# Will this change to a Trainium2 kernel pass its check?

The kernel runs 3 model parts in a row (qwen306, citri, f5) on the 8 cores of one Trainium2 chip. It is written with Tile and Bass and kept as a source tree under src/, which a build step joins into one file. The check builds it, runs it in the instruction-level simulator with the race detector on, and compares the outputs with a reference. The source before the change passes.

## The change

~~~diff
--- a/src/citri/config.py
+++ b/src/citri/config.py
@@ -8,6 +8,6 @@
 POSITIONS = 640
 EPS = 1e-6
 AHEAD = (3, 7)
-WARM = {"halo": 7, "gelu": 8, "pool": (2, 4), "gate": (5, 6)}
+WARM = {"halo": 7, "gelu": 8, "pool": (2, 4), "gate": (0, 6)}
 EDGE = 52
 
--- a/src/citri/plan.py
+++ b/src/citri/plan.py
@@ -24,8 +24,8 @@
     "g16": (20928, [P, 6], BF16),
     "cx0": (51648, [P, 3, 88], BF16),
     "cx1": (52192, [P, 3, 88], BF16),
-    "cy0": (52736, [P, 3, 88], BF16),
-    "cy1": (22880, [P, 3, 88], BF16),
+    "cy0": (53760, [P, 3, 88], BF16),
+    "cy1": (54304, [P, 3, 88], BF16),
     "part": (20992, [P, 6], F32),
     "parts": (21024, [P, 8, 6], F32),
     "pool": (21216, [P, 6], F32),
--- a/src/schedule.py
+++ b/src/schedule.py
@@ -50,23 +50,23 @@
         halo.gather(k, x, 2)
 def citri(k):
     t, f = k.t, k.f
-    with exchange(k, t["parts"][:]) as x:
+    mod = (f["mod"][:].rearrange("p (r f) -> p r f", r=8), f["modS"][:], "R p f -> S p R f")
+    with exchange(k, t["parts"][:], mod[0], sems=2) as x:
         block(k, 0)
         sums(k, x)
+        x.all_gather(mod, sem=1)
     gate(k, 0, "fup3")
-    mod = (f["mod"][:].rearrange("p (r f) -> p r f", r=8), f["modS"][:], "R p f -> S p R f")
     entry = [(f["hA"][:].rearrange("p r k t -> p r (k t)"), f["hS"][:].rearrange("p k t -> p (k t)"), "R p f -> S p R f"), (f["rsA"][:], f["rsS"][:], "R p f -> S p R f")]
     y0 = qwen_output.rows(k, 64, 128)
-    with exchange(k, t["parts"][:], *(out for out, _, _ in (mod, *entry)), *(out[:, 1:] for out, _ in y0), sems=5) as x:
-        x.all_gather(mod, sem=1)
+    with exchange(k, t["parts"][:], *(out for out, _, _ in entry), *(out[:, 1:] for out, _ in y0), sems=4) as x:
         block(k, 1)
         sums(k, x)
-        x.to_zero(y0, sem=4)
+        x.to_zero(y0, sem=3)
         gate(k, 1, None, lambda s: setup.prepare(k, s), lambda s, i, ready: setup.mean(k, s, i, ready))
         f5_attention.centre(k)
-        x.gather_each(entry[0], sem=2)
+        x.gather_each(entry[0], sem=1)
         f5_attention.norm(k)
-        x.gather_each(entry[1], sem=3, wait=True)
+        x.gather_each(entry[1], sem=2, wait=True)
         citri_output.own_rows(k)
 def f5(k):
     f, rows = k.f, (citri_output.rows(k), qwen_output.rows(k, 0, 64))
~~~

## Review

The diff moves cy0 and cy1 in src/citri/plan.py, sets WARM gate to (0, 6), and moves the mod all_gather into the first exchange. Which bytes do the tiles around cy0 and cy1 occupy in the plan of citri?

~~~text
$ cat -n src/citri/plan.py | sed -n '1,70p'
1	from src.citri.config import EDGE
2	from src.common.arena import BF16, F32, P, WORK
3	TABLE = {
4	    "dg0": (53760, [P, 30, 128], BF16),
5	    "dg1": (61440, [P, 30, 128], BF16),
6	    "xc0": (4096, [P, 6, 96], BF16),
7	    **{f"y16{g}": (5248 + 576 * g, [P, 3, 96], BF16) for g in range(2)},
8	    "eS": (6400, [P, 2, EDGE], BF16),
9	    "eA": (49152, [P, 12, 2, EDGE], BF16),
10	    "pre0": (8576, [P, 4, 92], F32),
11	    "cen": (10784, [P, 6, 92], F32),
12	    "sq": (35328, [P, 6, 128], BF16),
13	    "pre1": (14112, [P, 4, 92], F32),
14	    "bias": (15616, [P, 12], F32),
15	    "mean": (15680, [P, 92], F32),
16	    "rstd": (10048, [P, 92], F32),
17	    "h": (70080, [P, 6, 94], BF16),
18	    "hid": (71264, [P, 12, 94], BF16),
19	    "yb": (16384, [P, 6, 92], F32),
20	    "x1": (18592, [P, 6, 92], F32),
21	    "lsb": (16064, [P, 2, 6], F32),
22	    "sums": (20800, [P, 12, 2], F32),
23	    "g1": (20896, [P, 6], F32),
24	    "g16": (20928, [P, 6], BF16),
25	    "cx0": (51648, [P, 3, 88], BF16),
26	    "cx1": (52192, [P, 3, 88], BF16),
27	    "cy0": (52736, [P, 3, 88], BF16),
28	    "cy1": (22880, [P, 3, 88], BF16),
29	    "part": (20992, [P, 6], F32),
30	    "parts": (21024, [P, 8, 6], F32),
31	    "pool": (21216, [P, 6], F32),
32	    "pool16": (21248, [P, 6], BF16),
33	    "z16": (21280, [P, 1], BF16),
34	    "gate": (21312, [P, 6], F32),
35	    "lsh": (21344, [P, 2, 6], F32),
36	    "rs": (21408, [P, 1], F32),
37	    "diag": (21440, [P, 92], F32),
38	    "y1T": (21824, [P, 6, 88], BF16),
39	}
40	IN_RING = {"y1all": (33024, [P, 8, 768], BF16)}
41	ELSEWHERE = {"cup12": WORK + 36864, "cdown10": WORK + 43008}
42	def loads(ins):
43	    def cut(k):
44	        return lambda t: t[:, 0:3072].rearrange("p (k n) -> p k n", k=k)
45	    def rows(w):
46	        return w.rearrange("(k p) n -> p k n", p=P)
47	    out = []
48	    for b in (0, 1):
49	        for j in range(3):
50	            out.append((f"cup{b}{j}", 3072, [(cut(6), rows(ins[f"citri_w_up{b}"][:, 512 * j : 512 * (j + 1)]))]))
51	        for j in range(3):
52	            out.append((f"cdown{b}{j}", 3072, [(cut(4), rows(ins[f"citri_w_down{b}"][512 * j : 512 * (j + 1), :]))]))
53	        out.append((f"cse{b}", 1344, [
54	            (lambda t: t[:, 0:576].rearrange("p (k n) -> p k n", k=6), rows(ins[f"citri_w_sq{b}"])),
55	            (lambda t: t[0:96, 576:1344], ins[f"citri_w_ex{b}"][:, :]),
56	        ]))
57	    return out
~~~

The plan puts dg0 at 53760 with 30 x 128 x 2 = 7680 bytes, to 61440, so the moved cy0 (53760) and cy1 (54304 + 528 = 54832) lie inside dg0. Following those names from the plan: which lines write and read dg0, dg1, cx, cy, mod, modS and WARM?

~~~text
$ grep -rnE '\bdg[01{]|"dg|c[xy]\{|"c[xy]|cy[01]|cx[01]|"mod|modS|WARM|"y1T|y1all' src
src/citri/mix.py:6:from src.citri.config import A_AT, AHEAD, B_AT, C, COLS, CT, EPS, HT, TAPS, WARM
src/citri/mix.py:13:        m = s.dve(k.nc.vector.tensor_scalar(out=k.t[f"dg{b}"][:, i, :], in0=k.consts.ident[:], scalar1=k.consts.col(f"taps{b}", i), scalar2=None, op0=ALU.mult))
src/citri/mix.py:14:    s.ends_at(m, k.t[f"dg{b}"], k.consts.cols[1], k.consts.ident)
src/citri/mix.py:22:    n, dg = COLS[b], k.t[f"dg{b}"]
src/citri/mix.py:43:    warm(k, s, WARM["halo"], 4)
src/citri/mix.py:56:    s.ends_at(done, t["dg0"], c.cols16)
src/citri/mix.py:63:            m = s.dve(nc.vector.scalar_tensor_tensor(out=t["cen"][:, i, 0:n], in0=bank[:, i % 3, :], scalar=t["g1"][:, i : i + 1], in1=t[f"cx{g}"][:, i % 3, :], op0=ALU.mult, op1=ALU.add))
src/citri/mix.py:68:    s.ends_at(m, t["cx0"], t["cx1"], k.arena.psum[0])
src/citri/mix.py:110:            warm(k, s, WARM["gelu"], 7)
src/citri/mix.py:114:            s.ends_at(ahead[1], t["dg1"], t["xc0"])
src/citri/mix.py:189:        m = who(copy(t[f"cx{g}"][:], three(k.arena.bank(AHEAD[g]), n)))
src/citri/mix.py:190:        s.ends_at(m, t[f"cx{g}"], k.arena.psum[AHEAD[g] // 2])
src/citri/config.py:11:WARM = {"halo": 7, "gelu": 8, "pool": (2, 4), "gate": (5, 6)}
src/citri/output.py:11:        turned = s.pe(turn_blocks(s, ar.bank16(6), [t["y1T"][:, i, :] for i in range(CT)]))
src/citri/output.py:17:        m = s.act(nc.scalar.copy(t["y1all"][0:88, 0], ar.bank16(6)[0:88, 0:768]))
src/citri/output.py:19:        s.ends_at(m, t["y1all"], ar.psum[3])
src/citri/output.py:20:        s.ends_at(turned, t["y1T"], c.ident)
src/citri/output.py:22:    y = k.t["y1all"]
src/citri/output.py:28:            nc.sync.dma_start(out=out[first : first + 8 * n, :].rearrange("(r t) d -> t r d", t=n), in_=t["y1all"][slot : slot + n])
src/citri/gate.py:6:from src.citri.config import AHEAD, COLS, CT, POSITIONS, WARM
src/citri/gate.py:15:        self.got.append(s.act(k.nc.scalar.copy(k.t[f"cy{g}"][:], three(k.arena.bank(AHEAD[g]), COLS[1]))))
src/citri/gate.py:20:        for name, first in (("cx", True), ("cy", False)):
src/citri/gate.py:28:            m = self.k.nc.tensor.matmul(self.acc, t["g16"][:, i : i + 1].to_broadcast([128, 128]), t[f"cy{i // 3}"][:, i % 3, :], start=False, stop=i == CT - 1)
src/citri/gate.py:29:        s.ends_at(s.pe(m), self.k.arena.psum[0], *(t[x] for x in ("cx0", "cx1", "cy0", "cy1", "g16", "dg1")), self.k.consts.ones)
src/citri/gate.py:43:        warm(k, s, WARM["pool"][b], 6)
src/citri/gate.py:62:        warm(k, s, WARM["gate"][b], 6)
src/citri/gate.py:69:                m = s.dve(nc.vector.scalar_tensor_tensor(out=t["y1T"][:, i, :], in0=yb[:, i, :], scalar=t["gate"][:, i : i + 1], in1=rest[:, i, :], op0=ALU.mult, op1=ALU.add))
src/citri/gate.py:71:            s.ends_at(m, t["y1T"], t["x1"], t["yb"], t["cen"])
src/citri/plan.py:4:    "dg0": (53760, [P, 30, 128], BF16),
src/citri/plan.py:5:    "dg1": (61440, [P, 30, 128], BF16),
src/citri/plan.py:25:    "cx0": (51648, [P, 3, 88], BF16),
src/citri/plan.py:26:    "cx1": (52192, [P, 3, 88], BF16),
src/citri/plan.py:27:    "cy0": (52736, [P, 3, 88], BF16),
src/citri/plan.py:28:    "cy1": (22880, [P, 3, 88], BF16),
src/citri/plan.py:38:    "y1T": (21824, [P, 6, 88], BF16),
src/citri/plan.py:40:IN_RING = {"y1all": (33024, [P, 8, 768], BF16)}
src/main.py:8:    spec |= {f"f5_w_{n}": (None, EIGHT) for n in ("q", "k", "v", "mod")}
src/main.py:9:    return spec | {f"f5_b_{n}": (EIGHT,) for n in ("q", "k", "v", "mod")}
src/schedule.py:57:    mod = (f["mod"][:].rearrange("p (r f) -> p r f", r=8), f["modS"][:], "R p f -> S p R f")
src/qwen306/config.py:10:WARM = 6
(82 lines in all)
~~~

dg0 is written in src/citri/mix.py line 13 and handed to ends_at at line 56; dg1 is handed to ends_at in gate.py line 29 and in mix.py line 114; cx is written at mix.py line 189 and handed to ends_at at line 190. What last reads dg0, and does ends_at order the next user of those bytes?

~~~text
$ cat -n src/citri/mix.py | sed -n '1,70p'
1	from concourse import mybir
2	from src.common.mm import blocks, chain, cols
3	from src.common.norm import rstd_diagonal, spread
4	from src.common.order import Section
5	from src.common.warm import warm
6	from src.citri.config import A_AT, AHEAD, B_AT, C, COLS, CT, EPS, HT, TAPS, WARM
7	from src.citri.halo import blank_outside, own_columns
8	from src.f5 import setup as f5
9	ALU, ACT, AX = mybir.AluOpType, mybir.ActivationFunctionType, mybir.AxisListType
10	BACK = 1024.0 / C
11	def diagonals(k, s, b, part):
12	    for i in range(10 * part, 10 * part + 10):
13	        m = s.dve(k.nc.vector.tensor_scalar(out=k.t[f"dg{b}"][:, i, :], in0=k.consts.ident[:], scalar1=k.consts.col(f"taps{b}", i), scalar2=None, op0=ALU.mult))
14	    s.ends_at(m, k.t[f"dg{b}"], k.consts.cols[1], k.consts.ident)
15	def sums(k, x):
16	    x.all_gather((k.t["parts"][:], k.t["part"][:], "R p f -> S p R f"))
17	def y_of(k, b, i):
18	    return cols(k.arena.bank(0), i, COLS[b]) if i < 3 else k.arena.bank((1, 5, 4)[i - 3])[:, 0 : COLS[b]]
19	def three(bank, n):
20	    return bank[:, 0 : 3 * n].rearrange("p (k n) -> p k n", k=3)
21	def conv(k, s, b, bank, x, g):
22	    n, dg = COLS[b], k.t[f"dg{b}"]
23	    for i in range(3 * g, 3 * g + 3):
24	        m = chain(s, cols(k.arena.bank(bank), i % 3, n), [(dg[:, j * CT + i, :], x(i)[:, j : j + n]) for j in range(TAPS)])
25	    return s.pe(m)
26	def layer_scale(k, s):
27	    nc, t, c = k.nc, k.t, k.consts
28	    for b in (0, 1):
29	        m = s.dve(nc.vector.tensor_scalar(out=t["lsh"][:, b, :], in0=c.span(f"ls{b}"), scalar1=0.5, scalar2=None, op0=ALU.mult))
30	    s.dve.need(m)
31	    for b in (0, 1):
32	        m = s.dve(nc.vector.tensor_tensor(out=t["lsb"][:, b, :], in0=t["lsh"][:, b, :], in1=c.span(f"b_down{b}"), op=ALU.mult))
33	    s.ends_at(m, t["lsh"], t["lsb"])
34	def last_column(k, s, b):
35	    n = COLS[b]
36	    m = s.dve(k.nc.vector.tensor_copy(k.t["h"][:, :, n : n + 1], k.consts.span(f"b_a{b}").unsqueeze(2)))
37	    s.ends_at(m, k.t["h"])
38	    return m
39	def centred(k, s):
40	    nc, t, c, ar, n = k.nc, k.t, k.consts, k.arena, COLS[0]
41	    xc, tap = t["xc0"], c.where["taps0"][1]
42	    own = own_columns(k, s)
43	    warm(k, s, WARM["halo"], 4)
44	    s.pe.need(own)
45	    wide = lambda i: c.cols16[:, tap + i : tap + i + 1].to_broadcast([128, 128])
46	    m = chain(s, ar.bank(2)[:, 0:n], [(wide(j * CT + i), xc[:, i, j : j + n]) for i in range(CT) for j in range(TAPS)])
47	    s.act.need(s.pe(m))
48	    m = s.act(nc.scalar.activation(t["mean"][:, 0:n], ar.bank(2)[:, 0:n], ACT.Copy, scale=-1.0 / C))
49	    s.dve.need(m)
50	    last_column(k, s, 0)
51	    for g in range(2):
52	        done = conv(k, s, 0, g, lambda i: xc[:, i, :], g)
53	        s.dve.need(done)
54	        cen = s.dve(nc.vector.tensor_tensor(out=t["cen"][:, 3 * g : 3 * g + 3, 0:n], in0=three(ar.bank(g), n), in1=t["mean"][:, 0:n].unsqueeze(1).to_broadcast([128, 3, n]), op=ALU.add))
55	        yield cen
56	    s.ends_at(done, t["dg0"], c.cols16)
57	    s.ends_at(cen, ar.psum[0], t["mean"])
58	def joined(k, s):
59	    nc, t, n = k.nc, k.t, COLS[1]
60	    for g in range(2):
61	        bank = three(k.arena.bank(AHEAD[g]), n)
62	        for i in range(3 * g, 3 * g + 3):
63	            m = s.dve(nc.vector.scalar_tensor_tensor(out=t["cen"][:, i, 0:n], in0=bank[:, i % 3, :], scalar=t["g1"][:, i : i + 1], in1=t[f"cx{g}"][:, i % 3, :], op0=ALU.mult, op1=ALU.add))
64	        cen = t["cen"][:, 3 * g : 3 * g + 3, 0:n]
65	        s.dve.need(m)
66	        m = s.dve(nc.vector.scalar_tensor_tensor(out=cen, in0=k.arena.bank(0)[:, 0:n].unsqueeze(1).to_broadcast([128, 3, n]), scalar=-BACK, in1=cen, op0=ALU.mult, op1=ALU.add))
67	        yield m
68	    s.ends_at(m, t["cx0"], t["cx1"], k.arena.psum[0])
69	def block(k, b):
70	    nc, t, c, ar = k.nc, k.t, k.consts, k.arena
~~~

The same grep placed the writer of cy in src/citri/gate.py line 15, a reader at line 28 and WARM gate at line 62. What do those lines wait for, and what does warm with a count of 0 at block 0 change in the gate?

~~~text
$ cat -n src/citri/gate.py | sed -n '1,80p'
1	from concourse import mybir
2	from src.citri.mix import conv, last_column, three
3	from src.common.mm import chain, cols
4	from src.common.order import Section
5	from src.common.warm import warm
6	from src.citri.config import AHEAD, COLS, CT, POSITIONS, WARM
7	ALU, ACT, AX = mybir.AluOpType, mybir.ActivationFunctionType, mybir.AxisListType
8	class Ahead:
9	    def __init__(self, k, s):
10	        self.k, self.s, self.acc, self.got = k, s, k.arena.bank(0)[:, 0 : COLS[1]], []
11	    def conv(self, g):
12	        k, s = self.k, self.s
13	        done = conv(k, s, 1, AHEAD[g], lambda i: k.t[f"y16{g}"][:, i % 3, :], g)
14	        s.act.need(done)
15	        self.got.append(s.act(k.nc.scalar.copy(k.t[f"cy{g}"][:], three(k.arena.bank(AHEAD[g]), COLS[1]))))
16	        s.ends_at(self.got[g], k.arena.psum[AHEAD[g] // 2])
17	        s.ends_at(done, k.t[f"y16{g}"])
18	        return done
19	    def mean(self):
20	        for name, first in (("cx", True), ("cy", False)):
21	            for i in range(CT):
22	                self.s.pe.need(None if first else self.got[i // 3])
23	                self.k.nc.tensor.matmul(self.acc, self.k.consts.ones[:], self.k.t[f"{name}{i // 3}"][:, i % 3, :], start=first and i == 0, stop=False)
24	    def gated(self, ready):
25	        s, t = self.s, self.k.t
26	        s.pe.need(ready)
27	        for i in range(CT):
28	            m = self.k.nc.tensor.matmul(self.acc, t["g16"][:, i : i + 1].to_broadcast([128, 128]), t[f"cy{i // 3}"][:, i % 3, :], start=False, stop=i == CT - 1)
29	        s.ends_at(s.pe(m), self.k.arena.psum[0], *(t[x] for x in ("cx0", "cx1", "cy0", "cy1", "g16", "dg1")), self.k.consts.ones)
30	def gate(k, b, fill, during=None, behind=None):
31	    nc, t, c, ar = k.nc, k.t, k.consts, k.arena
32	    n = COLS[b]
33	    with Section(k, f"citri_gate{b}") as s:
34	        if b:
35	            during(s)
36	            x, yb, rest = t["x1"][:, :, 2 : 2 + n], t["yb"][:, :, 0:n], t["cen"][:, :, 0:n]
37	            ready = s.dve(nc.vector.tensor_tensor(out=rest, in0=yb, in1=x, op=ALU.add))
38	        else:
39	            last_column(k, s, 1)
40	            ahead = Ahead(k, s)
41	            s.sp.need(ahead.conv(0))
42	            k.stream.pump(s, fill)
43	        warm(k, s, WARM["pool"][b], 6)
44	        total = m = s.dve(nc.vector.tensor_reduce(out=t["pool"][:], in_=t["parts"][:].rearrange("p r f -> p f r"), axis=AX.X, op=ALU.add))
45	        s.dve.need(m)
46	        m = s.dve(nc.vector.scalar_tensor_tensor(out=t["pool16"][:], in0=t["pool"][:], scalar=1.0 / POSITIONS, in1=c.span(f"b_down{b}"), op0=ALU.mult, op1=ALU.add))
47	        w, _ = k.stream.use(s, f"cse{b}")
48	        s.pe.need(m)
49	        z = ar.bank(4)[0:96, 16:17]
50	        s.dve.need(s.pe(chain(s, z, [(cols(w.t, i, 96), t["pool16"][:, i : i + 1]) for i in range(CT)])))
51	        m = s.dve(nc.vector.tensor_scalar(out=t["z16"][0:96, :], in0=z, scalar1=c.col(f"b_sq{b}")[0:96, :], scalar2=0.0, op0=ALU.add, op1=ALU.max))
52	        if b == 0:
53	            ahead.conv(1)
54	        s.pe.need(m)
55	        gate, at = ar.bank(4)[:, 24:30], c.where[f"b_ex{b}"][1]
56	        nc.tensor.matmul(gate, c.ident[:], c.cols16[:, at : at + CT], start=True, stop=False)
57	        for i in range(CT):
58	            m = nc.tensor.matmul(gate[:, i : i + 1], w.t[0:96, 576 + 128 * i : 704 + 128 * i], t["z16"][0:96, :], start=False, stop=i == CT - 1)
59	        last = s.pe(m)
60	        if b == 0:
61	            ahead.mean()
62	        warm(k, s, WARM["gate"][b], 6)
63	        s.act.need(last)
64	        ex = s.act(nc.scalar.activation(t["gate"][:], gate, ACT.Tanh, scale=0.5))
65	        s.dve.need(ex)
66	        if b:
67	            s.dve.need(ready)
68	            for i in range(CT):
69	                m = s.dve(nc.vector.scalar_tensor_tensor(out=t["y1T"][:, i, :], in0=yb[:, i, :], scalar=t["gate"][:, i : i + 1], in1=rest[:, i, :], op0=ALU.mult, op1=ALU.add))
70	                behind(s, i, m)
71	            s.ends_at(m, t["y1T"], t["x1"], t["yb"], t["cen"])
72	        else:
73	            m = s.dve(nc.vector.tensor_scalar(out=t["g1"][:], in0=t["gate"][:], scalar1=1.0, scalar2=None, op0=ALU.add))
74	            s.ends_at(m, t["g1"])
75	            s.act.need(ex)
76	            ahead.gated(s.act(nc.scalar.activation(t["g16"][:], t["gate"][:], ACT.Copy, scale=2.0**-10)))
77	        k.stream.free(s, f"cse{b}", last)
78	        s.ends_at(ex, ar.psum[2])
79	        s.ends_at(last, c.cols16, c.ident)
80	        s.ends_at(m, *(t[x] for x in ("pool", "pool16", "z16", "gate")), c.cols[1], c.cols[2])
~~~

dg0 ends at the block 0 convolution (mix.py line 56), cy is copied by the Activation engine after the block 1 convolution (gate.py lines 14 and 15), and warm takes the count. From those lines: how does the common code define warm, place tiles, and order a new tile after its predecessor?

~~~text
$ grep -rnE 'TABLE|IN_RING|ELSEWHERE|WORK\b|def |class |for _ in|wait_ge|tile_release|add_dep|53760|5[0-9]{4}\b|6[01][0-9]{3}\b' src/common
src/common/mm.py:1:def chain(s, acc, pairs, ready=None, first=True, more=False):
src/common/mm.py:7:def blocks(t, k):
src/common/mm.py:9:def cols(ap, i, n=128):
src/common/mm.py:11:def turn_blocks(s, bank, sources):
src/common/norm.py:4:def mean_over_width(k, s, acc, tiles, ready):
src/common/norm.py:9:def rstd_diagonal(k, s, squares, ready, n, back, eps, bank, rs, diag, idle=0, spare=None):
src/common/norm.py:28:def spread(k, s, diag, n, bank, ready):
src/common/norm.py:34:def spread_rstd(k, s, squares, ready, n, back, eps, bank, rs, diag, idle=0, spare=None):
src/common/warm.py:1:def warm(k, s, n, bank):
src/common/warm.py:4:        for _ in range(n):
src/common/kit.py:7:class Kit:
src/common/kit.py:8:    def __init__(self, tc, ins, outs, stack):
src/common/kit.py:17:    def rank(self, *engines):
src/common/arena.py:6:WORK = KEEP + 8192
src/common/arena.py:8:class Arena:
src/common/arena.py:9:    def __init__(self, nc, stack):
src/common/arena.py:16:    def at(self, name, shape, dtype, offset):
src/common/arena.py:24:    def plan(self, table, prefix, base=WORK):
src/common/arena.py:26:    def bank(self, i):
src/common/arena.py:28:    def bank16(self, i):
src/common/stream.py:4:class Item:
src/common/stream.py:5:    def __init__(self, name, cols, parts):
src/common/stream.py:8:class Stream:
src/common/stream.py:9:    def __init__(self, kit):
src/common/stream.py:13:    def plan(self, loads, elsewhere={}):
src/common/stream.py:22:    def overwritten(self, item):
src/common/stream.py:25:    def fill(self, last):
src/common/stream.py:28:    def pump(self, s, last, engine=None):
src/common/stream.py:42:    def use(self, s, name):
src/common/stream.py:46:    def free(self, s, name, mark):
src/common/order.py:2:class Mark(NamedTuple):
src/common/order.py:5:class Lane:
src/common/order.py:6:    def __init__(self, engine, sem):
src/common/order.py:8:    def __call__(self, inst):
src/common/order.py:12:    def need(self, *marks):
src/common/order.py:15:                self.engine.wait_ge(m.lane.sem, m.n)
src/common/order.py:17:class Section:
src/common/order.py:18:    def __init__(self, kit, name):
src/common/order.py:26:    def __enter__(self):
src/common/order.py:30:    def dma(self, sem, out, in_, engine=None):
(78 lines in all)
~~~

mix.py line 8 and the schedule hunk name a f5 setup whose tiles hold mod and modS, and arena offsets are shared. Continuing from the diff's f tiles: which bytes do f5 mod, modS and their neighbours take, and does any lie at 53760 to 54832?

~~~text
$ cat -n src/f5/plan.py | sed -n '1,60p'
1	from src.common.arena import BF16, F32, P
2	from src.f5.config import PARTS, WIDE
3	KEPT = {
4	    "turn": (5504, [P, P], BF16),
5	    "cosT": (6144, [P, 512], BF16),
6	    "sinT": (7168, [P, 512], BF16),
7	}
8	TABLE = {
9	    "cnat": (74240, [P, 2, 4, 32], BF16),
10	    "c32": (66048, [32, 2, 512], BF16),
11	    "spread": (68096, [32, P], BF16),
12	    "th": (16128, [P, 8], F32),
13	    "sc16": (16160, [P, 8], BF16),
14	    "modS": (58944, [P, 6], F32),
15	    "mod": (58976, [P, 48], F32),
16	    "mod1": (59168, [P, 16], F32),
17	    "mb": (59232, [P, 16], F32),
18	    "bias": (59296, [P, 3], F32),
19	    "rs": (59328, [P, 1], F32),
20	    "sh16": (59360, [P, 8], BF16),
21	    "wt": (59392, [P, 384], F32),
22	    "xb": (0, [P, 8, 64], F32),
23	    "cen": (2048, [P, 8, 64], F32),
24	    "nrm": (4096, [P, 8, 64], F32),
25	    "sq": (6144, [P, 8, 64], BF16),
26	    "hS": (7168, [P, 6, 64], BF16),
27	    "rsS": (7936, [P, 64], F32),
28	    "rsA": (2048, [P, 8, 64], F32),
29	    "hA": (22880, [P, 8, 6, 64], BF16),
30	    "qn": (36864, [P, 3, 512], F32),
31	    "qb": (16384, [P, 3, 512], BF16),
32	    "t1": (59392, [P, 2, 512], BF16),
33	    "t2": (61440, [P, 2, 512], BF16),
34	    "qkT": (63488, [P, 2, 512], BF16),
35	    "V": (65536, [P, 4, 2, 66], BF16),
36	    "dg": (70912, [P, 64], F32),
37	    "row": (20480, [P, 2, 128], BF16),
38	    "mix": (20992, [P, 2, 128], BF16),
39	    "peak": (21504, [P, 8], BF16),
40	    "rinv": (21536, [P, 8], F32),
41	    "probT": (24576, [P, 2, 1024], BF16),
42	    "mS": (28800, [P, 8, 64], BF16),
43	    "mA": (29824, [P, 8, 64], BF16),
44	    "x2": (30848, [P, 8, 64], F32),
45	    "h2": (61440, [P, 8, 66], BF16),
46	    "bup": (60928, [P, 16], F32),
47	    "hid": (67840, [P, 16, 64], BF16),
48	    "y2T": (69888, [P, 8, 64], BF16),
49	    "x16": (71168, [P, 8, 64], BF16),
50	    **{f"y2all{i}": (36864 + 4096 * i, [64, 8, WIDE], BF16) for i in range(PARTS)},
51	}
52	def loads(ins):
53	    def cut(k, a=0, b=None):
54	        return lambda t: t[:].rearrange("p (k n) -> p k n", k=k)[:, :, a:b]
55	    def rows(w):
56	        return w.rearrange("(k p) n -> p k n", p=P)
57	    out = [(f"fmod{j}", 3072, [(cut(4), rows(ins["f5_w_mod"][512 * j : 512 * (j + 1), :]))]) for j in range(2)]
58	    out.append(("fqkv", 3072, [(cut(8, 128 * j, 128 * (j + 1)), rows(ins[f"f5_w_{n}"])) for j, n in enumerate("qkv")]))
59	    out += [(f"fwo{j}", 4096, [(cut(4), rows(ins["f5_w_o"][512 * j : 512 * (j + 1), :]))]) for j in range(2)]
60	    out += [(f"fup{j}", 4096, [(cut(8), rows(ins["f5_w_up"][:, 512 * j : 512 * (j + 1)]))]) for j in range(4)]
~~~

The diff changes the outputs and sems passed to exchange and the sem numbers passed to to_zero and gather_each in src/schedule.py. Continuing from that call: who increments and waits on each semaphore in exchange, and when is the receiving tile safe to be written by other cores?

~~~text
$ cat -n src/common/exchange.py | sed -n '1,80p'
1	from contextlib import contextmanager
2	from concourse import mybir
3	from concourse.replica_groups import CoreAddress, get_dma_mask_from_physical, logical_to_physical_core_id
4	ALL = [list(range(8))]
5	@contextmanager
6	def exchange(k, *outs, stream=None, sems=1):
7	    with k.tc.collective(replica_groups=ALL, shared_outs=list(outs), sems=sems, stream=stream, alternate_barrier_sems=True) as cc:
8	        yield Group(k, cc)
9	class Group:
10	    def __init__(self, k, cc):
11	        self.k, self.cc = k, cc
12	    def all_to_all(self, pairs, pattern, sem=0):
13	        inc = sum(self.cc.remote_dma_broadcast_einops(out, src, remote_sem=self.cc.sems[sem], rearrange=pattern) for out, src in pairs)
14	        self.cc.wait_inc(self.cc.sems[sem], inc, acquire=[out for out, _ in pairs])
15	    def all_gather(self, *moves, sem=0):
16	        inc = sum(self.cc.remote_dma_broadcast_einops(out, src, remote_sem=self.cc.sems[sem], repeat=pattern) for out, src, pattern in moves)
17	        self.cc.wait_inc(self.cc.sems[sem], inc, acquire=[out for out, _, _ in moves])
18	    def gather_each(self, *moves, sem=0, wait=False):
19	        for got, (out, src, pattern) in zip(self.cc.sems[sem:], moves):
20	            inc = self.cc.remote_dma_broadcast_einops(out, src, remote_sem=got, repeat=pattern)
21	            self.cc.wait_inc(got, inc, acquire=[out], block_collective=wait and out is moves[-1][0])
22	    def arms(self):
23	        for arm in self.k.tc.SwitchCoreId([mybir.EngineType.Pool]):
24	            rank, me = arm.logical % 8, arm.pa.phys
25	            def route(to, frm=me, arm=arm, rank=rank):
26	                phys = logical_to_physical_core_id(arm.logical - rank + to, arm.node_id_4)
27	                at = CoreAddress.from_physical(phys)
28	                return dict(pid=at.pnc, routing_id=at.rid, dma_engine_mask=get_dma_mask_from_physical(frm, phys))
29	            yield arm, rank, route
30	    def to_partner(self, *moves):
31	        for _, rank, route in self.arms():
32	            way = route(rank ^ 1)
33	            for sem, (out, src) in zip(self.cc.sems, moves):
34	                self.cc.remote_dma(out, src, remote_sem=sem, **way)
35	            got = way["dma_engine_mask"].bit_count()
36	        for sem, (out, _) in zip(self.cc.sems, moves):
37	            self.cc.wait_inc(sem, got, acquire=[out])
38	    def enter_zero(self, *outs):
39	        for _, rank, _ in self.arms():
40	            if not rank:
41	                self.cc.wait_entry_barrier(synchronizes=list(outs))
42	    def to_zero(self, *moves, sem=0, after=None, entered=False):
43	        for arm, rank, route in self.arms():
44	            if not rank and not entered:
45	                self.cc.wait_entry_barrier(synchronizes=[out[:, 1:] for move in moves for out, _ in move])
46	            for got, move in zip(self.cc.sems[sem:], moves):
47	                if rank:
48	                    way = route(0)
49	                    sent = {} if after is None else dict(local_sem=self.cc.sems[after])
50	                    for out, src in move:
51	                        self.cc.remote_dma(out[:, rank], src, remote_sem=got, **way, **sent)
52	                    if sent:
53	                        self.cc.wait_inc(sent["local_sem"], len(move) * way["dma_engine_mask"].bit_count(), acquire_for_writing=[src for _, src in move], block_collective=True)
54	                else:
55	                    peers = [logical_to_physical_core_id(arm.logical + r, arm.node_id_4) for r in range(1, 8)]
56	                    inc = sum(route(0, frm=p)["dma_engine_mask"].bit_count() for p in peers)
57	                    self.cc.wait_inc(got, inc * len(move), acquire=[out[:, 1:] for out, _ in move])
~~~

f5/plan.py line 15 puts mod at 58976 with 48 x 4 = 192 bytes, inside dg0 (53760 to 61440), and exchange.py line 7 hands it in as shared_outs before block(k, 0). modS lies at 58944. In block, where is dg0 last read, and where is modS written?

~~~text
$ cat -n src/citri/mix.py | sed -n '69,148p'
69	def block(k, b):
70	    nc, t, c, ar = k.nc, k.t, k.consts, k.arena
71	    n = COLS[b]
72	    part = lambda name, g: t[name][:, 3 * g : 3 * g + 3, 0:n]
73	    with Section(k, f"citri_mix{b}") as s:
74	        if b == 0:
75	            layer_scale(k, s)
76	            cond = f5.silu_cond(k, s)
77	        sq, h = [], []
78	        gain = c.span(f"g_a{b}").unsqueeze(2)
79	        for g, cen in enumerate(joined(k, s) if b else centred(k, s)):
80	            s.act.need(cen)
81	            sq.append(s.act(nc.scalar.activation(part("sq", g), part("cen", g), ACT.Square)))
82	            s.dve.need(cen)
83	            h.append(s.dve(nc.vector.tensor_tensor(out=part("h", g), in0=part("cen", g), in1=gain[:, 3 * g : 3 * g + 3].to_broadcast([128, 3, n]), op=ALU.mult)))
84	        up = []
85	        items = [k.stream.use(s, f"cup{b}{g}") for g in range(3)]
86	        def project(g, tiles, k0=0, k1=CT):
87	            s.pe.need(items[g][1])
88	            for i in tiles:
89	                pairs = [(cols(blocks(items[g][0].t, CT)[:, kk, :], i), t["h"][:, kk, 0 : n + 1]) for kk in range(k0, k1)]
90	                m = chain(s, cols(ar.bank(4 + g), i, n + 1), pairs, [h[kk // 3] for kk in range(k0, k1)], first=not k0, more=k1 < CT)
91	            return m
92	        for k0 in (0, 3):
93	            for g in range(3):
94	                project(g, (0,), k0, k0 + 3)
95	        rest = rstd_diagonal(k, s, [t["sq"][:, i, :] for i in range(CT)], [sq[i // 3] for i in range(CT)], n, BACK, EPS, 3, t["rs"], t["diag"])
96	        next(rest)
97	        for g in range(2):
98	            up.append(s.pe(project(g, range(1, 4))))
99	        def bias(g):
100	            s.dve.need(up[g])
101	            added = ar.bank(4 + g)[:, 0 : 4 * n + 4].rearrange("p (k n) -> p k n", k=4)[:, :, n]
102	            return s.dve(nc.vector.tensor_tensor(out=t["bias"][:, 4 * g : 4 * g + 4], in0=added, in1=c.span(f"b_up{b}")[:, 4 * g : 4 * g + 4], op=ALU.add))
103	        biased = [bias(0)]
104	        rstd, m = spread(k, s, t["diag"], n, 3, next(rest))
105	        s.dve.need(m)
106	        spreaded = s.dve(nc.vector.tensor_copy(t["rstd"][:, 0:n], rstd))
107	        s.ends_at(spreaded, ar.psum[1])
108	        up.append(s.pe(project(2, range(1, 4))))
109	        if b:
110	            warm(k, s, WARM["gelu"], 7)
111	        else:
112	            s.pe.need(spreaded)
113	            ahead = [conv(k, s, 1, AHEAD[g], lambda i: t["xc0"][:, i, 2:], g) for g in range(2)]
114	            s.ends_at(ahead[1], t["dg1"], t["xc0"])
115	            mod = f5.modulate(k, s, ar.bank(AHEAD[1])[:, 384:390], cond)
116	        gelu, summed = [], []
117	        pre = [t[f"pre{g}"][:, :, 0:n] if g < 2 else t["cen"][:, 0:4, 0:n] for g in range(3)]
118	        for g in range(3):
119	            if g:
120	                biased.append(bias(g))
121	            s.dve.need(up[g], spreaded, h[1], sq[1])
122	            m = s.dve(nc.vector.tensor_tensor(out=pre[g], in0=ar.bank(4 + g)[:, 0 : 4 * n + 4].rearrange("p (k n) -> p k n", k=4)[:, :, 0:n], in1=t["rstd"][:, 0:n].unsqueeze(1).to_broadcast([128, 4, n]), op=ALU.mult))
123	            s.act.need(m, biased[g])
124	            for i in range(4 * g, 4 * g + 4):
125	                out = nc.scalar.activation(t["hid"][:, i, 0:n], pre[g][:, i % 4, :], ACT.Gelu_apprx_tanh, bias=t["bias"][:, i : i + 1])
126	            gelu.append(s.act(out))
127	        s.ends_at(m, t["rstd"], ar.psum[3])
128	        s.ends_at(gelu[1], t["pre0"], t["pre1"])
129	        s.ends_at(gelu[2], t["bias"], t["cen"])
130	        for g in range(3):
131	            four = slice(4 * g, 4 * g + 4)
132	            s.dve.need(gelu[g])
133	            for e, at in enumerate((slice(A_AT[b], A_AT[b] + 64), slice(B_AT[b], B_AT[b] + 16))):
134	                m = s.dve(nc.vector.tensor_reduce(out=t["sums"][:, four, e], in_=t["hid"][:, four, at], axis=AX.X, op=ALU.add))
135	            s.dve.need(m)
136	            summed.append(s.dve(nc.vector.tensor_copy(t["hid"][:, four, n : n + 2], t["sums"][:, four, :])))
137	        s.ends_at(summed[2], t["sums"])
138	        downs = [k.stream.use(s, f"cdown{b}{j}") for j in range(3)]
139	        w = lambda kk, i: cols(blocks(downs[kk // 4][0].t, 4)[:, kk % 4, :], i)
140	        pooled = ar.bank(4)[:, 0 : 2 * CT]
141	        def add(acc, i, g, c0, c1, last):
142	            for kk in range(4 * g, 4 * g + 4):
143	                m = nc.tensor.matmul(acc, w(kk, i), t["hid"][:, kk, c0:c1], start=False, stop=last and kk == HT - 1)
144	            return m
145	        for g in range(3):
146	            s.pe.need(gelu[g], downs[g][1])
147	            if g == 0:
148	                nc.tensor.matmul(ar.bank(0)[:, 0 : 3 * n], ar.warm[:, 0:128], ar.warm[:, 0 : 3 * n], start=True, stop=False)
~~~

mix.py lines 52 to 56 last read dg0, and line 115 calls f5.modulate, which likely produces modS; its write was not shown in these lines. From exchange.py lines 7 to 21 and plan lines: how does arena.py place tiles, and what orders tiles with overlapping bytes?

~~~text
$ cat -n src/common/arena.py | sed -n '1,40p'
1	from concourse import mybir
2	BF16, F32 = mybir.dt.bfloat16, mybir.dt.float32
3	P = 128
4	RING = 126 * 1024
5	KEEP = RING
6	WORK = KEEP + 8192
7	TOTAL = 207 * 1024
8	class Arena:
9	    def __init__(self, nc, stack):
10	        self.nc = nc
11	        self.base = (nc.sbuf_base + 31) // 32 * 32
12	        stack.enter_context(nc.sbuf_tensor("arena", [P, TOTAL], mybir.dt.uint8))
13	        self.placed = {}
14	        self.warm = self.at("warm", [P, 512], BF16, KEEP + 4480)
15	        self.psum = [nc.alloc_psum_tensor(f"pair{i}", [P, 1024], F32) for i in range(4)]
16	    def at(self, name, shape, dtype, offset):
17	        size = 4 if dtype == F32 else 2
18	        for n in shape[1:]:
19	            size *= n
20	        assert offset + size <= TOTAL, (name, offset, size)
21	        t = self.nc.alloc_sbuf_tensor_at(name, list(shape), dtype, offset=self.base + offset)
22	        self.placed[name] = t
23	        return t
24	    def plan(self, table, prefix, base=WORK):
25	        return {n: self.at(f"{prefix}_{n}", shape, dtype, base + off) for n, (off, shape, dtype) in table.items()}
26	    def bank(self, i):
27	        return self.psum[i // 2][:, (i % 2) * 512 : (i % 2 + 1) * 512]
28	    def bank16(self, i):
29	        return self.bank(i).bitcast(BF16)
~~~

exchange.py line 7 calls k.tc.collective with shared_outs, and lines 14 to 21 call wait_inc with acquire. Following those names into the library: where are collective, shared_outs, the entry barrier, wait_inc and block_collective defined?

~~~text
$ grep -rnE 'def collective|shared_outs|entry_barrier|def wait_inc|block_collective|def all_waits|acquire_for_writing' lib/concourse
(library or docs, not printed)
~~~

arena.py lines 16 to 25 allocate fixed SBUF offsets, so mod and dg0 truly share bytes. The library search pointed to lib/concourse/tile.py lines 607 to 678 for collective rules. What does the entry barrier order for shared_outs, and does wait_inc without block_collective hold a later send?

~~~text
$ cat -n lib/concourse/tile.py | sed -n '596,675p'
(library or docs, not printed)
~~~

tile.py lines 605 to 629 showed that a collective's remote-wait markers on its sems, without block_collective, execute nothing themselves, and that its ready signal and transfers go out on Pool's queue, where a token holds them and the markers in order; those lines left shared_outs unexplained. Which lines of that file say what the ready signal waits for on shared_outs, and whether a later local read of them is refused?

~~~text
$ grep -rnE 'shared_outs|eady signal|race|overwrit|before the (barrier|signal|entry)' lib/concourse/tile.py
(library or docs, not printed)
~~~

The listing did not show what the ready signal awaits on shared_outs or whether a local read is refused; that stays open. mod covers bytes 5216 to 5408 of dg0 (58976 - 53760, plus 192), inside diagonals 20 and 21 at 256 bytes each, which conv reads in block 0. Does the changed kernel let a remote mod write meet those reads unordered?

## Verdict

1. The change sends mod in the first exchange, opened before block(k, 0), moves cy0 and cy1 into dg0's bytes, and sets the first gate warm count to 0.
2. cy0 (53760 to 54288) and cy1 (54304 to 54832) do not overlap each other. gate.py lines 13 to 15 copy them after a block 1 convolution on PE, traced behind dg0's last read (mix.py lines 52 to 56). That hazard likely stays closed.
3. The sem numbers 0 to 1 and 0 to 3 fit sems=2 and sems=4.
4. mod (58976 to 59168, f5/plan.py line 15) lies in dg0 (53760 to 61440), in diagonals 20 and 21, which mix.py line 24 reads.
5. Before, mod was in the shared_outs of the second exchange, opened after block 0, so each core's readiness likely followed its dg0 reads.
6. Now readiness is likely signalled before block 0. A fast core may finish its block and write mod into a slow core still reading dg0. Its parts wait does not help: exchange.py line 17 omits block_collective, and tile.py lines 606 and 607 say such markers execute nothing, so the mod send does not await the peers' parts.
7. This weighs most: the remote write and the PE reads are unordered. The exact wait of the ready signal on shared_outs was not read and remains open. Data race is the likely result.

Forecast: data race.

## The check

~~~text
tile_stack_qwen306_citri_f5.py: 33 modules, 1999 lines
E   concourse.bass_interp.WorkerRaceCondition: Worker process crashed during simulation: 1 (exit code 1), 2 (exit code 1), 3 (exit code 1), 4 (exit code 1), 5 (exit code 1), 6 (exit code 1), 7 (exit code 1)
E   Worker 1 raised bass_rust.RaceCondition: Multi-core race on timed_kernel/f_mod_213: prior op issued by core 0, current op issued by core 7 (detected on core 0)
E   WRITE(timed_kernel/f_mod_213) without proper synchronization with prior op READ(timed_kernel/c_dg0_170) which is core 0 PE instruction #1421, but this WRITE is only synchronized with core 0 PE instructions through #1357.
E   Prior Instruction I-4308 :  PE Matmult out=[dt.float32@pair0_set+512:[[1024, 128], [1, 92]]] in=[dt.bfloat16@timed_kernel/c_xc0_172_set+291:[[576, 128], [1, 92]], dt.bfloat16@timed_kernel/c_dg0_170_set+2688:[[3840, 128], [1, 128]]] start_tensor_calc=False stop_tensor_calc=False tile_size=(128, 128) tile_position=(0, 0)  layer=timed_kernel
E   Current Instruction I-4741 :  PL RemoteDMABroadcastHostgenTriggerAnt wait:S[lane_pe]>=107 out=[dt.float32@timed_kernel/f_mod_213_set:[[48, 128], [1, 48]]] in=[dt.float32@timed_kernel/f_modS_212_set:[[6, 128], [1, 6]]] contiguous_bytes=24 remote_sem=137 remote_sem_name=collective_7_88 local_sem_update=SyncUpdate(sync_type='semaphore', id=146, ant_name='DMAHOSTGEN3_88', update_mode='sem-add-imm', update_value=16, update_reg=None) src_stride_d=0 src_stride_i=262144 src_stride_j=0 dst_stride_s=24 dst_stride_i=262144 dst_stride_j=0 dim_i=128 dim_j=1 dst_shared=False cce=0 cce_dtype=0 replica_group_size=8 port_peer_only=False  layer=timed_kernel
E   Prior READ AP: PhysicalAccessPattern(ap=[[3840, 128], [1, 128]], offset=2688, dtype=dt.bfloat16, dynamic_ap_info=None, memref='timed_kernel/c_dg0_170', memsetref='timed_kernel/c_dg0_170_set', shape_register=None, bass_ap=None)
E   Current WRITE AP: PhysicalAccessPattern(ap=[[48, 128], [1, 6]], offset=42, dtype=dt.float32, dynamic_ap_info=None, memref='timed_kernel/f_mod_213', memsetref='timed_kernel/f_mod_213_set', shape_register=None, bass_ap=None)
E   Shadow view of prior READ:716
E   Shadow view of current WRITE:1841
E   Prior Instruction Traceback:
E     File "test_sim_stack_qwen306_citri_f5.py", line 1161, in test_tile_stack_qwen306_citri_f5
E       _rtest()
E     File "test_sim_stack_qwen306_citri_f5.py", line 867, in test_tile_stack_qwen306_citri_f5
E       _ret = tile_stack_qwen306_citri_f5_kernel(tc, ins, outs)
E     File "src/main.py:12, in tile_stack_qwen306_citri_f5_kernel
E       schedule__run(common_kit__Kit(tc, ins, outs, stack))
E     File "src/schedule.py:32, in schedule__run
E       schedule__citri(k)
E     File "src/schedule.py:55, in schedule__citri
E       citri_mix__block(k, 0)
E     File "src/citri/mix.py:79, in citri_mix__block
E       for g, cen in enumerate(citri_mix__joined(k, s) if b else citri_mix__centred(k, s)):
E     File "src/citri/mix.py:52, in citri_mix__centred
E       done = citri_mix__conv(k, s, 0, g, lambda i: xc[:, i, :], g)
E     File "src/citri/mix.py:24, in citri_mix__conv
E       m = common_mm__chain(s, common_mm__cols(k.arena.bank(bank), i % 3, n), [(dg[:, j * citri_config__CT + i, :], x(i)[:, j : j + n]) for j in range(citri_config__TAPS)])
E     File "src/common/mm.py:5, in common_mm__chain
E       m = s.kit.nc.tensor.matmul(acc, lhs, rhs, start=first and i == 0, stop=not more and i == len(pairs) - 1)
E   Current Instruction Traceback:
E     File "test_sim_stack_qwen306_citri_f5.py", line 1161, in test_tile_stack_qwen306_citri_f5
E       _rtest()
E     File "test_sim_stack_qwen306_citri_f5.py", line 867, in test_tile_stack_qwen306_citri_f5
E       _ret = tile_stack_qwen306_citri_f5_kernel(tc, ins, outs)
E     File "src/main.py:12, in tile_stack_qwen306_citri_f5_kernel
E       schedule__run(common_kit__Kit(tc, ins, outs, stack))
E     File "src/schedule.py:32, in schedule__run
E       schedule__citri(k)
E     File "src/schedule.py:57, in schedule__citri
E       x.all_gather(mod, sem=1)
E     File "src/common/exchange.py:16, in all_gather
...
E       trigger = self.tc.nc.gpsimd.remote_dma_broadcast_einops(
E     File "concourse/bass.py", line 830, in remote_dma_broadcast_einops
E   (The other workers' errors are in this exception's `raised`, and on stderr.)
1 failed
~~~

## Finding the cause

The run reports a data race: core 7's mod broadcast writes f_mod while core 0's PE matmul reads dg0. With cy0 moved, citri's table leaves bytes 52736 to 53760 empty, after cx1 (52192 + 528 = 52720) and before dg0. Which other tables or stream placements under src put anything there?

~~~text
$ grep -rnE 'WORK|ELSEWHERE|arena\.(at|plan)|\.plan\(|\(5[0-9]{4},|\(4[0-9]{4},|\(36864|\(3[0-9]{4},' src
src/citri/plan.py:2:from src.common.arena import BF16, F32, P, WORK
src/citri/plan.py:4:    "dg0": (53760, [P, 30, 128], BF16),
src/citri/plan.py:9:    "eA": (49152, [P, 12, 2, EDGE], BF16),
src/citri/plan.py:12:    "sq": (35328, [P, 6, 128], BF16),
src/citri/plan.py:25:    "cx0": (51648, [P, 3, 88], BF16),
src/citri/plan.py:26:    "cx1": (52192, [P, 3, 88], BF16),
src/citri/plan.py:27:    "cy0": (53760, [P, 3, 88], BF16),
src/citri/plan.py:28:    "cy1": (54304, [P, 3, 88], BF16),
src/citri/plan.py:40:IN_RING = {"y1all": (33024, [P, 8, 768], BF16)}
src/citri/plan.py:41:ELSEWHERE = {"cup12": WORK + 36864, "cdown10": WORK + 43008}
src/schedule.py:22:    plan = k.arena.plan
src/schedule.py:26:    k.stream.plan(qplan.loads(k.ins))
src/schedule.py:27:    k.stream.plan(cplan.loads(k.ins), cplan.ELSEWHERE)
src/schedule.py:28:    k.stream.plan(fplan.loads(k.ins))
src/qwen306/plan.py:9:    "cos": (32768, [P, 8, 64], BF16),
src/qwen306/plan.py:10:    "sin": (33792, [P, 8, 64], BF16),
src/qwen306/plan.py:11:    "gain": (35840, [P, 256], BF16),
src/qwen306/plan.py:12:    "ga16": (36352, [P, 8], BF16),
src/qwen306/plan.py:13:    "ga": (36384, [P, 8], F32),
src/qwen306/plan.py:14:    "qk": (36864, [P, 2, 384], BF16),
src/qwen306/plan.py:15:    "t1": (38400, [P, 2, 384], BF16),
src/qwen306/plan.py:16:    "t2": (39936, [P, 2, 384], BF16),
src/qwen306/plan.py:17:    "rop": (41472, [P, 2, 384], BF16),
src/qwen306/plan.py:18:    "junkx0": (43008, [P, 1024], BF16),
src/qwen306/plan.py:21:    "stat": (45056, [P, 128], F32),
src/qwen306/plan.py:22:    "qkT": (45568, [P, 3, 1024], BF16),
src/qwen306/plan.py:23:    "V": (30208, [P, 8, 130], BF16),
src/qwen306/plan.py:24:    "mix": (34816, [P, 2, 256], BF16),
src/qwen306/plan.py:25:    "peak": (36416, [P, 16], F32),
src/qwen306/plan.py:26:    "rinv": (36480, [P, 16], F32),
src/qwen306/plan.py:29:    "wsq": (53760, [P, 2048], BF16),
src/qwen306/plan.py:45:    "rb": (30720, [P, 128], F32),
src/qwen306/plan.py:46:    "y0T": (31232, [P, 8, 128], BF16),
src/qwen306/plan.py:47:    "y0n": (33280, [P, 1024], BF16),
src/qwen306/plan.py:49:IN_RING = {f"y0all{i}": (at, [P, 8, c1 - c0], BF16) for i, (at, (c0, c1)) in enumerate(zip((54528, 60672, 122112), PIECES))}
src/common/arena.py:6:WORK = KEEP + 8192
src/common/arena.py:24:    def plan(self, table, prefix, base=WORK):
src/common/stream.py:20:            item.t = self.kit.arena.at(f"w_{name}", [P, cols], BF16, item.at)
src/common/consts.py:7:        self.kit, at = kit, kit.arena.at
src/f5/plan.py:14:    "modS": (58944, [P, 6], F32),
(51 lines in all)
~~~

The mod tile must also be safe from its new bytes' users until its last read. From the tile names mod and modS in src/f5/plan.py: which lines under src/f5 read or write them and declare their ends?

~~~text
$ grep -rnE '"mod[S1]?"|"mb"|def (prepare|modulate|mean|silu_cond)|"(xb|qn|wt|cnat)"' src/f5
src/f5/mlp.py:20:    return f["mod"][:, 8 * chunk + i : 8 * chunk + i + 1]
src/f5/mlp.py:25:    s.dve(nc.vector.tensor_copy(f["h2"][:, :, 64:65], f["mod"][:, 8 * SHIFT_M : 8 * SHIFT_M + 8].unsqueeze(2)))
src/f5/mlp.py:38:            x2 = s.dve(nc.vector.scalar_tensor_tensor(out=f["x2"][:, i, :], in0=cols(bank, i % 2, 64), scalar=gate(f, GATE_A, i), in1=f["xb"][:, i, :], op0=ALU.mult, op1=ALU.add))
src/f5/mlp.py:58:        h.append(s.dve(nc.vector.tensor_tensor(out=f["h2"][:, a, 0:64], in0=f["cen"][:, a, :], in1=wide(f["mod1"][:, 8:16][:, a]), op=ALU.mult)))
src/f5/mlp.py:59:    xb = s.dve(nc.vector.tensor_tensor(out=f["xb"][:], in0=f["x2"][:], in1=f["mb"][:, 8:16].unsqueeze(2).to_broadcast([128, KT, 64]), op=ALU.add))
src/f5/mlp.py:60:    s.ends_at(h[1], f["mod1"])
src/f5/mlp.py:62:    s.ends_at(xb, f["x2"], f["mb"])
src/f5/mlp.py:139:            m = s.dve(nc.vector.scalar_tensor_tensor(out=f["y2T"][:, i, :], in0=cols(ar.bank(DOWN[part]), i % n, 64), scalar=gate(f, GATE_M, i), in1=f["xb"][:, i, :], op0=ALU.mult, op1=ALU.add))
src/f5/mlp.py:146:    s.ends_at(y[-1], f["xb"], f["mod"], f["y2T"], ar.psum[1], ar.psum[2], c.ident)
src/f5/setup.py:7:        m = s.dma(k.loads[2], k.f["cnat"][:, j], k.ins[n].rearrange("(i p) f -> p i f", p=128))
src/f5/setup.py:8:    s.ends_at(m, k.f["cnat"])
src/f5/setup.py:19:    s.dve.need(s.pe(turn_blocks(s, ar.bank16(7), [f["cnat"][:, j, i, :] for j in range(2) for i in range(4)])))
src/f5/setup.py:27:    s.ends_at(m, f["spread"], f["cnat"], f["c32"], f["cosT"], f["sinT"], ar.psum[3])
src/f5/setup.py:28:def silu_cond(k, s):
src/f5/setup.py:37:def modulate(k, s, acc, ready):
src/f5/setup.py:51:    m = s.dve(k.nc.vector.tensor_tensor(out=k.f["modS"][:], in0=acc, in1=k.consts.span("f5_b_mod"), op=ALU.add))
src/f5/setup.py:52:    s.ends_at(m, k.f["modS"], k.consts.cols[2])
src/f5/setup.py:57:        nc.vector.tensor_scalar(out=f["mod1"][:, 8 * j : 8 * j + 8], in0=f["mod"][:, 8 * scale : 8 * scale + 8], scalar1=1.0, scalar2=None, op0=ALU.add)
src/f5/setup.py:58:        m = s.dve(nc.vector.tensor_tensor(out=f["mb"][:, 8 * j : 8 * j + 8], in0=f["mod"][:, 8 * gate : 8 * gate + 8], in1=c.span(bias), op=ALU.mult))
src/f5/setup.py:59:    s.ends_at(m, f["mod"], f["mod1"], f["mb"], c.cols[2])
src/f5/setup.py:61:def prepare(k, s):
src/f5/setup.py:65:    sh = s.dve(nc.vector.tensor_copy(f["sh16"][:], f["mod"][:, 8 * SHIFT_A : 8 * SHIFT_A + 8]))
src/f5/setup.py:78:    w, gain = blocks(item.t, KT), lambda i: f["mod1"][:, i : i + 1]
src/f5/setup.py:82:            m = s.dve(nc.vector.tensor_scalar(out=f["wt"][:], in0=w[:, i + 6, :], scalar1=gain(i + 6), scalar2=None, op0=ALU.mult))
src/f5/setup.py:84:            m = s.dve(nc.vector.scalar_tensor_tensor(out=w[:, i, :], in0=w[:, i, :], scalar=gain(i), in1=f["wt"][:], op0=ALU.mult, op1=ALU.add))
src/f5/setup.py:87:    s.ends_at(m, item.t, f["wt"], f["mod1"])
src/f5/setup.py:88:def mean(k, s, i, ready):
src/f5/plan.py:9:    "cnat": (74240, [P, 2, 4, 32], BF16),
src/f5/plan.py:14:    "modS": (58944, [P, 6], F32),
src/f5/plan.py:15:    "mod": (58976, [P, 48], F32),
src/f5/plan.py:16:    "mod1": (59168, [P, 16], F32),
src/f5/plan.py:17:    "mb": (59232, [P, 16], F32),
src/f5/plan.py:21:    "wt": (59392, [P, 384], F32),
src/f5/plan.py:22:    "xb": (0, [P, 8, 64], F32),
src/f5/plan.py:30:    "qn": (36864, [P, 3, 512], F32),
src/f5/attention.py:23:        marks = [s.dve(nc.vector.tensor_scalar(out=f["xb"][:, i, :], in0=k.t["y1T"][:, source(i), 0:64], scalar1=f["mb"][:, i : i + 1], scalar2=None, op0=ALU.add)) for i in range(KT)]
src/f5/attention.py:24:        s.ends_at(marks[-1], f["xb"], f["mb"], k.t["y1T"])
src/f5/attention.py:41:        n = s.dve(nc.vector.tensor_tensor(out=f["qn"][:, j, :], in0=ar.bank(j), in1=rstd, op=ALU.mult))
src/f5/attention.py:43:        biased.append(s.act(nc.scalar.activation(f["qb"][:, j, :], f["qn"][:, j, :], ACT.Identity, bias=f["bias"][:, j : j + 1], scale=scale)))
src/f5/attention.py:68:    s.ends_at(biased[2], f["bias"], f["qn"], f["qb"])
~~~

The race is between the first exchange's mod send and the block 0 matmuls. From the changed src/schedule.py hunk: what runs ahead of citri, on bytes that a moved mod might share, and where does the first exchange open?

~~~text
$ cat -n src/schedule.py | sed -n '1,75p'
1	from src.citri import output as citri_output
2	from src.citri import halo
3	from src.citri import plan as cplan
4	from src.citri.gate import gate
5	from src.citri.mix import block, sums
6	from src.common.arena import KEEP
7	from src.common.exchange import exchange
8	from src.common.kit import ACT, DVE, SP
9	from src.f5 import attention as f5_attention
10	from src.f5 import mlp as f5_mlp
11	from src.f5 import output as f5_output
12	from src.f5 import plan as fplan
13	from src.f5 import setup
14	from src.f5.config import PARTS
15	from src.qwen306 import mlp as qmlp
16	from src.qwen306 import output as qwen_output
17	from src.qwen306 import plan as qplan
18	from src.qwen306.attention import Woven
19	from src.qwen306.oproj import own_x
20	from src.qwen306.start import start, vectors
21	def plans(k):
22	    plan = k.arena.plan
23	    k.q = plan(qplan.TABLE, "q") | plan(qplan.IN_RING, "q", 0)
24	    k.t = plan(cplan.TABLE, "c") | plan(cplan.IN_RING, "c", 0)
25	    k.f = plan(fplan.TABLE, "f") | plan(fplan.KEPT, "f", KEEP)
26	    k.stream.plan(qplan.loads(k.ins))
27	    k.stream.plan(cplan.loads(k.ins), cplan.ELSEWHERE)
28	    k.stream.plan(fplan.loads(k.ins))
29	def run(k):
30	    plans(k)
31	    qwen(k)
32	    citri(k)
33	    f5(k)
34	def qwen(k):
35	    q = k.q
36	    start(k)
37	    k.rank(SP, ACT)
38	    own_x(k)
39	    k.stream.fill("up2")
40	    vectors(k)
41	    with exchange(k, q["mixRB"][:], q["mixRA"][:], sems=2) as x:
42	        Woven(k).run("cup00")
43	        for sem, half in enumerate("BA"):
44	            x.all_to_all([tuple(q[f"mix{side}{half}"][:].rearrange("p r h t -> p r (h t)") for side in "RS")], "R p S f -> S p R f", sem=sem)
45	    k.rank(DVE)
46	    qmlp.own_pass(k)
47	    with exchange(k, q["partR0"][:], q["partR1"][:], k.t["eA"][:], sems=3) as x:
48	        qmlp.partner_pass(k, x)
49	        qmlp.finish(k, "fwo0")
50	        halo.gather(k, x, 2)
51	def citri(k):
52	    t, f = k.t, k.f
53	    mod = (f["mod"][:].rearrange("p (r f) -> p r f", r=8), f["modS"][:], "R p f -> S p R f")
54	    with exchange(k, t["parts"][:], mod[0], sems=2) as x:
55	        block(k, 0)
56	        sums(k, x)
57	        x.all_gather(mod, sem=1)
58	    gate(k, 0, "fup3")
59	    entry = [(f["hA"][:].rearrange("p r k t -> p r (k t)"), f["hS"][:].rearrange("p k t -> p (k t)"), "R p f -> S p R f"), (f["rsA"][:], f["rsS"][:], "R p f -> S p R f")]
60	    y0 = qwen_output.rows(k, 64, 128)
61	    with exchange(k, t["parts"][:], *(out for out, _, _ in entry), *(out[:, 1:] for out, _ in y0), sems=4) as x:
62	        block(k, 1)
63	        sums(k, x)
64	        x.to_zero(y0, sem=3)
65	        gate(k, 1, None, lambda s: setup.prepare(k, s), lambda s, i, ready: setup.mean(k, s, i, ready))
66	        f5_attention.centre(k)
67	        x.gather_each(entry[0], sem=1)
68	        f5_attention.norm(k)
69	        x.gather_each(entry[1], sem=2, wait=True)
70	        citri_output.own_rows(k)
71	def f5(k):
72	    f, rows = k.f, (citri_output.rows(k), qwen_output.rows(k, 0, 64))
73	    with exchange(k, f["mA"][:], *(out[:, 1:] for move in rows for out, _ in move), sems=4) as x:
74	        x.to_zero(*rows, sem=1, after=3)
75	        f5_attention.qkv(k)
~~~

The listing over src put wsq of the qwen306 plan at 53760, and the one over src/f5 showed mod read as late as src/f5/mlp.py line 139; schedule.py line 54 opens the exchange before block 0. The listing over src was partial. Does any qwen306 tile reach into 52736 to 53760?

~~~text
$ cat -n src/qwen306/plan.py | sed -n '1,60p'
1	from src.common.arena import BF16, F32, P
2	from src.qwen306.config import GROUPS, PIECES
3	QKV = (("q", 0, 256), ("k", 256, 128), ("v", 384, 128))
4	TABLE = {
5	    **{f"xin{i}": (2048 * i, [P, 1024], BF16) for i in range(8)},
6	    "xT": (66048, [P, 4, 8, 128], BF16),
7	    "ropeA": (20480, [P, 8, 2, 128], BF16),
8	    "ropeB": (24576, [P, 8, 2, 128], BF16),
9	    "cos": (32768, [P, 8, 64], BF16),
10	    "sin": (33792, [P, 8, 64], BF16),
11	    "gain": (35840, [P, 256], BF16),
12	    "ga16": (36352, [P, 8], BF16),
13	    "ga": (36384, [P, 8], F32),
14	    "qk": (36864, [P, 2, 384], BF16),
15	    "t1": (38400, [P, 2, 384], BF16),
16	    "t2": (39936, [P, 2, 384], BF16),
17	    "rop": (41472, [P, 2, 384], BF16),
18	    "junkx0": (43008, [P, 1024], BF16),
19	    "junkx1": (16384, [P, 1024], BF16),
20	    "junk": (28672, [P, 2, 384], BF16),
21	    "stat": (45056, [P, 128], F32),
22	    "qkT": (45568, [P, 3, 1024], BF16),
23	    "V": (30208, [P, 8, 130], BF16),
24	    "mix": (34816, [P, 2, 256], BF16),
25	    "peak": (36416, [P, 16], F32),
26	    "rinv": (36480, [P, 16], F32),
27	    **{f"prob{i}": (4096 * i, [P, 2, 1024], BF16) for i in range(2)},
28	    "probT": (8192, [P, 2, 2048], BF16),
29	    "wsq": (53760, [P, 2048], BF16),
30	    "wsk": (64000, [P, 1024], BF16),
31	    "wsv": (18432, [P, 1024], BF16),
32	    **{f"mix{side}{half}": (at, [P, 8, 2, 64], BF16)
33	       for side, half, at in (("S", "A", 53760), ("S", "B", 55808), ("R", "A", 57856), ("R", "B", 59904))},
34	    "xo": (61952, [P, 1024], BF16),
35	    "xoT": (64000, [P, 8, 128], BF16),
36	    "x2T": (0, [P, 8, 128], F32),
37	    "sqT": (16384, [P, 8, 128], BF16),
38	    "h2T": (18432, [P, 8, 128], BF16),
39	    "hidO": (20480, [P, 12, 128], BF16),
40	    "hidP": (23552, [P, 12, 128], BF16),
41	    "h2P": (8576, [P, 8, 128], BF16),
42	    "h2S": (14720, [P, 8, 128], BF16),
43	    **{f"part{side}{i}": (at + 3072 * i, [P, (6, 2)[i], 128], F32) for side, at in (("S", 10624), ("R", 70144)) for i in range(2)},
44	    "sil": (26624, [P, 2, 512], F32),
45	    "rb": (30720, [P, 128], F32),
46	    "y0T": (31232, [P, 8, 128], BF16),
47	    "y0n": (33280, [P, 1024], BF16),
48	}
49	IN_RING = {f"y0all{i}": (at, [P, 8, c1 - c0], BF16) for i, (at, (c0, c1)) in enumerate(zip((54528, 60672, 122112), PIECES))}
50	def loads(ins):
51	    def cut(k):
52	        return lambda t: t[:].rearrange("p (k n) -> p k n", k=k)
53	    def rows(w):
54	        return w.rearrange("(k p) n -> p k n", p=P)
55	    out = [(f"w{w}", 8 * n, [(cut(8), ins[f"qwen306_w_{w}"].rearrange("(p k) n -> p k n", k=8))]) for w, _, n in QKV]
56	    for j in range(4):
57	        out.append((f"wo{j}", 4096, [(cut(4), rows(ins["qwen306_w_o"][512 * j : 512 * (j + 1), :]))]))
58	    for j in range(GROUPS):
59	        for w in ("gate", "up"):
60	            out.append((f"{w}{j}", 4096, [(cut(8), rows(ins[f"qwen306_w_{w}"][:, 512 * j : 512 * (j + 1)]))]))
~~~

src/f5/plan.py line 50 places the y2all tiles at 36864 + 4096 x i with shape [64, 8, WIDE], and mod is in use until its end at mlp.py line 146. What are PARTS and WIDE, so that the last y2all's end is known?

~~~text
$ grep -rnE 'PARTS|WIDE' src/f5
src/f5/config.py:7:PARTS, WIDE = 4, 256
src/f5/output.py:2:from src.f5.config import PARTS, WIDE
src/f5/output.py:6:        for part in range(PARTS):
src/f5/output.py:7:            (nc.sync, nc.scalar)[part % 2].dma_start(out=out[:, WIDE * part : WIDE * part + WIDE].rearrange("(r t) d -> t r d", t=64), in_=f[f"y2all{part}"][:])
src/f5/mlp.py:6:from src.f5.config import EPS, GATE_A, GATE_M, HT, KT, PARTS, SHIFT_M, WARM, WIDE
src/f5/mlp.py:114:    y, n = [], KT // PARTS
src/f5/mlp.py:122:        rows = ar.bank16(TURN[part])[0:64, 0:WIDE]
src/f5/mlp.py:132:    for part in range(PARTS):
src/f5/mlp.py:143:    turn(PARTS - 1)
src/f5/plan.py:2:from src.f5.config import PARTS, WIDE
src/f5/plan.py:50:    **{f"y2all{i}": (36864 + 4096 * i, [64, 8, WIDE], BF16) for i in range(PARTS)},
~~~

The src listing also named src/common/stream.py line 20, where streamed weights get their place. Do streamed weights stay out of the work area, except for those that plan lists as placed elsewhere?

~~~text
$ cat -n src/common/stream.py | sed -n '1,50p'
1	from src.common.arena import BF16, P, RING
2	from src.common.order import Section
3	SEMS = 12
4	class Item:
5	    def __init__(self, name, cols, parts):
6	        self.name, self.cols, self.parts = name, cols, parts
7	        self.at = self.t = self.sem = self.mark = self.section = self.freed = None
8	class Stream:
9	    def __init__(self, kit):
10	        self.kit = kit
11	        self.sems = [kit.tc.alloc_semaphore(f"ring{i}") for i in range(SEMS)]
12	        self.items, self.order, self.issued, self.head = {}, [], 0, 0
13	    def plan(self, loads, elsewhere={}):
14	        for name, cols, parts in loads:
15	            self.items[name] = item = Item(name, cols, parts)
16	            item.at, item.sem = elsewhere.get(name), self.sems[len(self.order) % SEMS]
17	            if item.at is None:
18	                item.at = self.head if self.head + 2 * cols <= RING else 0
19	                self.head = item.at + (2 * cols + 31) // 32 * 32
20	            item.t = self.kit.arena.at(f"w_{name}", [P, cols], BF16, item.at)
21	            self.order.append(item)
22	    def overwritten(self, item):
23	        end = item.at + 2 * item.cols
24	        return [o for o in self.order[: self.order.index(item)] if o.at < end and item.at < o.at + 2 * o.cols]
25	    def fill(self, last):
26	        with Section(self.kit, f"stream_{last}") as s:
27	            self.pump(s, last)
28	    def pump(self, s, last, engine=None):
29	        while self.issued < len(self.order):
30	            item = self.order[self.issued]
31	            self.issued += 1
32	            for before in self.overwritten(item):
33	                assert before.freed, f"{item.name} would overwrite {before.name}, still in use"
34	                if before.freed[0] is s:
35	                    s.sp.need(before.freed[1])
36	            for view, src in item.parts:
37	                item.mark = s.dma(item.sem, view(item.t), src, engine)
38	            item.section = s
39	            s.ends_at(item.mark, item.t)
40	            if item.name == last:
41	                return item
42	    def use(self, s, name):
43	        item = self.items[name]
44	        assert item.section is not None, f"{name} is not loaded yet"
45	        return item, (item.mark if item.section is s else None)
46	    def free(self, s, name, mark):
47	        self.items[name].freed = (s, mark)
48	        s.ends_at(mark, self.items[name].t)
~~~

No qwen306 tile reaches 52736 to 53760: qkT ends at 45568 + 6144 = 51712 and wsq starts at 53760. PARTS is 4 and WIDE 256, so y2all3 ends at 49152 + 4096 = 53248; stream.py line 18 keeps ordinary weights in RING. Does mod at 53248, ending at 53440 before dg0, pass?

The race detector names core 7's write of f_mod on core 0, unordered with core 0's PE read of c_dg0 at element offset 2688. That is byte 53760 + 5376 = 59136, inside mod (58976 to 59168). The diff lists mod in the first exchange (src/schedule.py line 54) and sends it at line 57. Readiness is likely signalled before block(k, 0), whose matmuls read dg0 in src/citri/mix.py line 24. The send follows the sender's own work, and the parts wait in src/common/exchange.py line 17 does not block it. The earlier exchange for mod opened after block 0. Moving that send and the shared output earlier set the race off, while src/f5/plan.py line 15 kept mod inside dg0.

~~~diff
--- a/src/f5/plan.py
+++ b/src/f5/plan.py
@@ -12,7 +12,7 @@
     "th": (16128, [P, 8], F32),
     "sc16": (16160, [P, 8], BF16),
     "modS": (58944, [P, 6], F32),
-    "mod": (58976, [P, 48], F32),
+    "mod": (53248, [P, 48], F32),
     "mod1": (59168, [P, 16], F32),
     "mb": (59232, [P, 16], F32),
     "bias": (59296, [P, 3], F32),
~~~

The check likely passes. mod then occupies 53248 to 53440, beyond cx1 and y2all3 and before dg0, cy0 and wsq, so the early remote write meets no read of dg0. The early send, the moved cy tiles and the shorter warm-up remain.

~~~text
tile_stack_qwen306_citri_f5.py: 33 modules, 1999 lines
Relative error of output 0 in the simulator: 3.041e-03
Relative error of output 1 in the simulator: 3.607e-03
Relative error of output 2 in the simulator: 4.467e-03
1 passed
~~~

## Why

In src/f5/plan.py the changed kernel kept mod at 58976 to 59168, inside dg0 (53760 to 61440 in src/citri/plan.py). In src/schedule.py the change lists mod in citri's first exchange, opened before block(k, 0), and sends it there after sums. The failing run raised RaceCondition: core 7's broadcast wrote f_mod on core 0, synchronized with core 0's PE instructions only through #1357, while the prior read of dg0 was #1421, traced to src/citri/mix.py line 24. Moving mod alone to 53248, clear of dg0, passed. The runs do not separate the earlier opening from the earlier send, nor show when readiness was signalled.

With mod inside dg0, the kernel failed when mod's exchange opened before block 0 and passed when it opened after block 0; with mod clear of dg0, it passed with the earlier opening.

Read before the verdict: src/citri/plan.py:1-70, src/citri/mix.py:1-70, src/citri/gate.py:1-80, src/f5/plan.py:1-60, src/common/exchange.py:1-80, src/citri/mix.py:69-148, src/common/arena.py:1-40, lib/concourse/tile.py:596-675.
